# Will this change to a Trainium2 kernel pass its check?

The kernel runs 3 model parts in a row (loftr, citri, dsdec) on the 8 cores of one Trainium2 chip. It is written with Tile and Bass and kept as a source tree under src/, which a build step joins into one file. The check builds it, runs it in the instruction-level simulator with the race detector on, and compares the outputs with a reference. The source before the change passes.

## The change

~~~diff
--- a/src/citri/pair.py
+++ b/src/citri/pair.py
@@ -1,9 +1,9 @@
 from src.common import exchange
 from src.common.sections import solo
 HALF = 16
-def norm(k):
-    with solo(k, "pair", k.a.h3[:], k.a.h3p[:]):
-        exchange.to_partner(k, ((k.mark.h3, 1),), k.a.h3p[:], k.a.h3[:], k.pair.h3, k.pair.credit)
+def norm(k, more, *tensors):
+    with solo(k, "pair", k.a.h3[:], k.a.h3p[:], *tensors):
+        exchange.to_partner(k, ((k.mark.h3, 1),), k.a.h3p[:], k.a.h3[:], k.pair.h3, k.pair.credit, more)
         k.nc.gpsimd.nop().then_inc(k.mark.pair, 1)
     k.tc.no_sync_barrier()
 def parts(k, n):
--- a/src/common/exchange.py
+++ b/src/common/exchange.py
@@ -9,7 +9,7 @@
             cc.wait_inc(recv, inc, acquire=[dst])
         return cc.last_trigger
 GATHER = dict(repeat="R p f -> S p R f")
-def to_partner(k, ready, dst, src, there, credit=None):
+def to_partner(k, ready, dst, src, there, credit=None, more=None):
     pool = k.nc.gpsimd
     for arm in pool.switch_core_id(n=CHIP_ARMS):
         other = target(arm, arm.logical % 8 ^ 1)
@@ -19,4 +19,6 @@
         pool.remote_dma(dst, src, remote_sem=there, local_sem=k.sent.pair, **other)
         if credit:
             pool.remote_sem_update(remote_sem=credit, local_sem=k.sent.pair, **other)
+        if more:
+            more(arm)
 
--- a/src/common/kernel.py
+++ b/src/common/kernel.py
@@ -7,7 +7,7 @@
 RING = 8
 SMALL = "gains taps citri dsdec edge x0 x1 loftr keys values issued latent bdown"
 SECTIONS = "state dense pair gate attend project mlp final"
-MARKS = "state gate kvs qs mixs os hid3 pair y0 rows0 y0r y1r h3 parts rows1 y1 out0 out1 out2 out3"
+MARKS = "state gate kvs qs mixs os hid3 pair y0 y0r y1r h3 parts rows1 y1 out0 out1 out2 out3"
 ROWS = "y0 y1 fs"
 class Kernel:
     def __init__(self, tc, ins, outs):
--- a/src/common/rows.py
+++ b/src/common/rows.py
@@ -3,18 +3,19 @@
 def keep(k, places, own):
     for dst, src in places[0]:
         k.nc.sync.dma_start(out=dst, in_=src).then_inc(own, 16)
+def arm_sends(k, arm, places, far, sent, ready=()):
+    pool, rank = k.nc.gpsimd, arm.logical % 8
+    if rank:
+        for sem, value in ready:
+            pool.wait_ge(sem, value)
+        for dst, src in places[rank]:
+            pool.remote_dma(dst, src, remote_sem=far, local_sem=sent, **target(arm, 0))
+        pool.nop().then_inc(far, arrivals(len(places[rank])))
 def send(k, places, far, sent, ready=(), ends=()):
-    pool = k.nc.gpsimd
-    for arm in pool.switch_core_id(n=CHIP_ARMS):
-        rank = arm.logical % 8
-        if rank:
-            for sem, value in ready:
-                pool.wait_ge(sem, value)
-            for dst, src in places[rank]:
-                pool.remote_dma(dst, src, remote_sem=far, local_sem=sent, **target(arm, 0))
-            pool.nop().then_inc(far, arrivals(len(places[rank])))
-            for sem, count in ends:
-                pool.wait_ge(sem, engines(arm) * count)
+    for arm in k.nc.gpsimd.switch_core_id(n=CHIP_ARMS):
+        arm_sends(k, arm, places, far, sent, ready)
+        for sem, count in ends if arm.logical % 8 else ():
+            k.nc.gpsimd.wait_ge(sem, engines(arm) * count)
 def landed(k, every, far, count, own, mark):
     sp = k.nc.sync
     sp.clobber_nop([sp.lower_ap(every[:, :])])
--- a/src/schedule.py
+++ b/src/schedule.py
@@ -44,7 +44,7 @@
     return wait, lambda n: cache.copied(k, n, b, (bank,), before[0], alone=True)
 def second(k, n):
     a = k.a
-    with section(k, "dense", "0123", plan1.DENSE + plan2.DENSE, ("h3", 1, "h3 wuk", "4567"), ("y0r", 3, "y0r")):
+    with section(k, "dense", "0123", plan1.DENSE + plan2.DENSE, ("h3", 1, "wuk", "4567"), ("y0r", 3, "y0r h3")):
         stream.behind(k, 1)
         n = vectors.columns(k, n)
         n = mlp.bias(k, n)
@@ -79,7 +79,7 @@
     k.tc.no_sync_barrier()
     return n, [u.act - 3 + b for b in range(4)]
 def half(k, n, free):
-    with section(k, "pair", "0123", plan2.PAIR, ("gate", 3, "e2s hid2 wup wgate", "4567")):
+    with section(k, "pair", "0123", plan2.PAIR, ("gate", 3, "e2s hid2 wup wgate psend", "4567")):
         stream.behind(k, 2)
         load3.latent(k)
         n = vectors.pad(k, n, k.a.wgate)
@@ -97,7 +97,7 @@
     return n
 def third(k, n):
     a = k.a
-    with section(k, "gate", "01234567", plan3.GATE, ("kvs", 1, "kvs"), ("qs", 2, "qs"), ("y1r", 1, "y1r")):
+    with section(k, "gate", "01234567", plan3.GATE, ("kvs", 1, "kvs"), ("qs", 2, "qs y1r")):
         stream.behind(k, 3)
         stream.run(k, plan3.WUV, load3.third(k))
         n = down.own(k, n, range(6))
@@ -150,11 +150,7 @@
     state.gather(k)
     stream.release(k)
     n, free = second(k, n)
-    with solo(k, "rows0", k.y0[:, :], a.y0r[:]):
-        rows.send(k, out.places(k, k.y0), k.far.y0, k.sent.y0)
-        k.nc.gpsimd.nop().then_inc(k.mark.rows0, 1)
-    k.tc.no_sync_barrier()
-    pair.norm(k)
+    pair.norm(k, lambda arm: rows.arm_sends(k, arm, out.places(k, k.y0), k.far.y0, k.sent.y0), k.y0[:, :], a.y0r[:])
     stream.release(k)
     n = half(k, n, free)
     gate.gather(k)
@@ -165,7 +161,7 @@
     (n,) = got
     stream.release(k)
     with solo(k, "rows1", k.y1[:, :], a.y1r[:]):
-        rows.send(k, out2.places(k, k.y1), k.far.y1, k.sent.y1)
+        rows.send(k, out2.places(k, k.y1), k.far.y1, k.sent.y1, ((k.mark.y1r, 1),))
         k.nc.gpsimd.nop().then_inc(k.mark.rows1, 1)
     k.tc.no_sync_barrier()
     with solo(k, "y0", k.y0[:, :], a.y0r[:]):
~~~

## Review

The diff moves the y0 sends into pair.norm, drops the rows0 mark and changes the tuples of sections second, half and third in src/schedule.py. This look reads lines 40-119 of that file, where these three sections stand: which steps do they hold, and where are the marks of the tuples passed on?

~~~text
$ cat -n src/schedule.py | sed -n '40,119p'
40	    before = []
41	    def wait(n):
42	        before.append(n.pe)
43	        return cache.turned(k, n, b, (bank,))
44	    return wait, lambda n: cache.copied(k, n, b, (bank,), before[0], alone=True)
45	def second(k, n):
46	    a = k.a
47	    with section(k, "dense", "0123", plan1.DENSE + plan2.DENSE, ("h3", 1, "h3 wuk", "4567"), ("y0r", 3, "y0r")):
48	        stream.behind(k, 1)
49	        n = vectors.columns(k, n)
50	        n = mlp.bias(k, n)
51	        n = norm2.bias(k, n)
52	        n = conv.diagonals(k, n, range(8))
53	        n = down.begin(k, n)
54	        stream.run(k, plan3.LAT[2], [load3.cache(k, 2)])
55	        stream.run(k, plan1.WO, load.weights(k, "w_o"))
56	        stream.run(k, plan3.LAT[3], [*(load3.cache(k, b) for b in range(3, 6)), load3.keys(k)])
57	        n = cache.latents(k, n, 2, ((1, 6, 0),))
58	        consts.warm(k, 5, 16)
59	        n = state.total(k, n)
60	        n = query.mix(k, n)
61	        n = o = oproj.run(k, n)
62	        n = mlp.norm(k, n, *between(k, 3, (3, 4, 0, 0)))
63	        n = mlp.up(k, n)
64	        n = vectors.turn(k, n)
65	        n = mlp.down(k, n)
66	        stream.run(k, plan1.WMUP, load.weights(k, "w_mup", "w_mdown"))
67	        stream.run(k, plan2.WUP, load2.second(k, o.pe))
68	        down.bias(k)
69	        n, ready = conv.edges(k, n)
70	        n = conv.run(k, n, ready, lambda n: out.copy(k, out.turn(k, n), n.pe + 1, k.mark.y0r))
71	        c = n.pe
72	        n = vectors.blank(k, n)
73	        n = norm2.run(k, n, c, *between(k, 4, (4, 5, 0, 0)))
74	        k.nc.vector.wait_ge(k.dve, n.dve)
75	        k.nc.vector.nop().then_inc(k.mark.h3, 1)
76	        n = u = up.run(k, n, True)
77	        stream.run(k, plan3.WQ, load3.second(k, c))
78	        close(k, n, "dense")
79	    k.tc.no_sync_barrier()
80	    return n, [u.act - 3 + b for b in range(4)]
81	def half(k, n, free):
82	    with section(k, "pair", "0123", plan2.PAIR, ("gate", 3, "e2s hid2 wup wgate", "4567")):
83	        stream.behind(k, 2)
84	        load3.latent(k)
85	        n = vectors.pad(k, n, k.a.wgate)
86	        n = cache.keys(k, n, 4)
87	        n = cache.latents(k, n, 5, ((6, 7, 0),))
88	        before = n.act
89	        n = up.run(k, n, False, free, down.rows(k, n, before))
90	        n = n._replace(pe=n.pe + 1)
91	        n = gate.sums(k, n, k.mark.gate)
92	        m, act = n, n.act
93	        n = down.partial(k, n, range(1), act)
94	        n = gate.squeeze(k, n, k.mark.gate)
95	        n = down.partial(k, n, range(1, 8), act)
96	        close(k, n, "pair")
97	    return n
98	def third(k, n):
99	    a = k.a
100	    with section(k, "gate", "01234567", plan3.GATE, ("kvs", 1, "kvs"), ("qs", 2, "qs"), ("y1r", 1, "y1r")):
101	        stream.behind(k, 3)
102	        stream.run(k, plan3.WUV, load3.third(k))
103	        n = down.own(k, n, range(6))
104	        n = gate.excite(k, n)
105	        n = w = down.own(k, n, range(6, 8))
106	        n = gate.forward(k, n)
107	        n = f = query3.norm(k, n)
108	        n = h = down.scaled(k, n, w.pe)
109	        n = query3.project(k, n, f, k.mark.kvs)
110	        n = query3.absorb(k, n, k.mark.qs)
111	        k.nc.tensor.wait_ge(k.mark.qs, 2)
112	        n = g = down.gated(k, n, h.act)
113	        n = cache.rotary(k, n, (1, 2, 3))
114	        n = out2.turn(k, n, g.dve, k.mark.y1r)
115	        close(k, n, "gate")
116	    return n
117	def fourth(k, n):
118	    with section(k, "attend", "0123456", plan3.ATTEND, ("mixs", 1, "mixs")):
119	        stream.behind(k, 4)
~~~

The diff moves the y0 sends into pair.norm and adds a wait on k.mark.y1r before the y1 sends. This look reads lines 120-190 of src/schedule.py, where both hunks lie: in which order do the sections run after the moved sends, and who waits for y0 and y1 there?

~~~text
$ cat -n src/schedule.py | sed -n '120,190p'
120	        stream.run(k, plan3.WO, load3.fourth(k))
121	        n = p = scores.pack(k, n)
122	        n = final.blank(k, n)
123	        n = vectors.pad(k, n, k.a.wupg)
124	        k.nc.tensor.wait_ge(k.act, p.act)
125	        k.nc.tensor.wait_ge(k.dve, p.dve)
126	        n = u = scores.past(k, n, 0, range(5))
127	        n = latent.norm(k, n)
128	        n = scores.past(k, n, 1, range(2))
129	        n = m = weights.maximum(k, n._replace(dve=n.dve), 0, u.pe)
130	        n = r = latent.rotary(k, n, m.dve - 3)
131	        n = e = weights.powers(k, n, 0, m.dve)
132	        n = scores.new(k, n, r.dve)
133	        n = v = scores.past(k, n, 1, range(2, 5))
134	        n = q = weights.late(k, n, 0, n.dve)
135	        n = x = weights.maximum(k, n, 1, v.pe)
136	        n = f = weights.factors(k, n, 0, q.act)
137	        n = weights.powers(k, n, 1, x.dve)
138	        n = z = weights.late(k, n, 1, x.dve)
139	        n = weights.turn(k, n, 0, f.dve)
140	        n = g = weights.factors(k, n, 1, z.act)
141	        n = weights.turn(k, n, 1, g.dve)
142	        n = context.context(k, n)
143	        n = context.mix(k, n, k.mark.mixs)
144	        consts.warm(k, 3, 24)
145	        close(k, n, "attend")
146	    return n
147	def run(k):
148	    a = k.a
149	    n = first(k)
150	    state.gather(k)
151	    stream.release(k)
152	    n, free = second(k, n)
153	    with solo(k, "rows0", k.y0[:, :], a.y0r[:]):
154	        rows.send(k, out.places(k, k.y0), k.far.y0, k.sent.y0)
155	        k.nc.gpsimd.nop().then_inc(k.mark.rows0, 1)
156	    k.tc.no_sync_barrier()
157	    pair.norm(k)
158	    stream.release(k)
159	    n = half(k, n, free)
160	    gate.gather(k)
161	    stream.release(k)
162	    pair.parts(k, n)
163	    got = []
164	    query3.scatter(k, lambda: got.append(third(k, n)))
165	    (n,) = got
166	    stream.release(k)
167	    with solo(k, "rows1", k.y1[:, :], a.y1r[:]):
168	        rows.send(k, out2.places(k, k.y1), k.far.y1, k.sent.y1)
169	        k.nc.gpsimd.nop().then_inc(k.mark.rows1, 1)
170	    k.tc.no_sync_barrier()
171	    with solo(k, "y0", k.y0[:, :], a.y0r[:]):
172	        rows.keep(k, out.places(k, k.y0), k.own.y0)
173	        rows.landed(k, k.y0, k.far.y0, 3, (k.own.y0, 48), k.mark.y0)
174	    rows.store(k, k.y0[:, :], k.outs[0][:, :])
175	    n = fourth(k, n)
176	    with solo(k, "y1", k.y1[:, :], a.y1r[:]):
177	        rows.keep(k, out2.places(k, k.y1), k.own.y1)
178	        rows.landed(k, k.y1, k.far.y1, 2, (k.own.y1, 32), k.mark.y1)
179	    sent = oproj3.gather_mix(k)
180	    rows.store(k, k.y1[0:512, :], k.outs[1][0:512, :], sent)
181	    with section(k, "project", "34", plan3.PROJECT, ("os", 1, "os")):
182	        n = oproj3.oproj(k, n, k.mark.os)
183	        consts.warm(k, 3, 32)
184	        close(k, n, "project")
185	    oproj3.gather_o(k)
186	    stream.release(k)
187	    with section(k, "mlp", "2356", plan3.MLP, ("hid3", 1, "hid3")):
188	        stream.behind(k, 5)
189	        stream.run(k, plan3.WDOWN, load3.sixth(k))
190	        n = mlp3.norm(k, n)
~~~

The last results showed second, then the rows0 block at lines 153-156, pair.norm, half, gate.gather and third; at 100 y1r stood in a tuple with its own mark, and 171-178 hold the landed counts. src/citri/pair.py imports solo from src/common/sections.py. What do section and solo do with the tuples, their tile names, the mark counts and the bank strings?

~~~text
$ cat -n src/common/sections.py | sed -n '1,80p'
1	CLOSERS = 4
2	def section(k, name, banks, names, *ready):
3	    done = {(getattr(k.fin, name), CLOSERS): k.a.pick(names, banks)} | {(getattr(k.mark, m), value): k.a.pick(*what) for m, value, *what in ready}
4	    return k.tc.tile_critical(name=name, done=done)
5	def solo(k, mark, *tensors):
6	    return k.tc.tile_critical(name=mark, done={(getattr(k.mark, mark), 1): list(tensors)})
7	def close(k, n, name):
8	    for engine, sem, count in ((k.nc.tensor, k.pe, n.pe), (k.nc.scalar, k.act, n.act), (k.nc.vector, k.dve, n.dve), (k.nc.gpsimd, k.pool, n.pool)):
9	        engine.wait_ge(sem, count)
10	        engine.nop().then_inc(getattr(k.fin, name), 1)
~~~

The lines of src/common/sections.py showed done as a map from a mark and its count to the picked tiles and banks, so the diff moves h3 to y0r at 3 and y1r to qs at 2. The diff splits send in src/common/rows.py. Which engine runs keep and landed, on which ranks, and does either wait for a mark before reading y0r or y1r?

~~~text
$ cat -n src/common/rows.py | sed -n '1,60p'
1	from concourse import mybir
2	from src.common.cores import CHIP_ARMS, arrivals, engines, target
3	def keep(k, places, own):
4	    for dst, src in places[0]:
5	        k.nc.sync.dma_start(out=dst, in_=src).then_inc(own, 16)
6	def send(k, places, far, sent, ready=(), ends=()):
7	    pool = k.nc.gpsimd
8	    for arm in pool.switch_core_id(n=CHIP_ARMS):
9	        rank = arm.logical % 8
10	        if rank:
11	            for sem, value in ready:
12	                pool.wait_ge(sem, value)
13	            for dst, src in places[rank]:
14	                pool.remote_dma(dst, src, remote_sem=far, local_sem=sent, **target(arm, 0))
15	            pool.nop().then_inc(far, arrivals(len(places[rank])))
16	            for sem, count in ends:
17	                pool.wait_ge(sem, engines(arm) * count)
18	def landed(k, every, far, count, own, mark):
19	    sp = k.nc.sync
20	    sp.clobber_nop([sp.lower_ap(every[:, :])])
21	    for sem, value in ((far, arrivals(count)), own):
22	        sp.wait_ge(sem, value)
23	    sp.nop().then_inc(mark, 1)
24	def store(k, every, out, send=None):
25	    store = k.nc.sync.dma_start(out=out, in_=every, cond=k.nc.sync.partition_id() == 0, max_dma_last_dim=512)
26	    if send:
27	        order = mybir.DependencyInfo(mybir.DependencyClass.Sync, mybir.DependencyReason.DATA)
28	        k.tc.add_manual_dep(store.ins, send.ins.name, order, reason="behind the send")
29	    k.tc.no_sync_barrier()
~~~

Lines 3-5 of src/common/rows.py showed keep on nc.sync, with no rank test, while the ready waits of send at 10-12 stand under if rank, so rank 0 skips the new y1r wait. This grep lists y0r, y1r, rows0, rows1, psend and k.mark.qs in src: who writes y0r and y1r, and where are their marks raised?

~~~text
$ grep -rnE 'y0r|y1r|rows0|rows1|psend|mark\.qs|mark\.pair|mark\.h3|h3p|sent\.y0' src
src/citri/down.py:46:        nc.scalar.activation(out=a.psend[:, o, :], in_=out, func=AF.Identity, bias=a.vc2[:, at:at + 1]).then_inc(k.act, 1)
src/citri/plan.py:6:    "ident brow pat y0o gb2 h3p psend vc2 wdown wsq ysb wuk wukT wkv lat5 latT5 "
src/citri/up.py:9:    x, j, width = (a.h3, 0, 129) if own else (a.h3p, 1, 128)
src/citri/out.py:8:    nc.scalar.copy(a.y1r[:], a.bf(6)).then_inc(mark, 1)
src/citri/out.py:11:    return [[(every[96 + 116 * r:212 + 116 * r, :], k.a.y1r[0:116, :]), (every[12 * r:12 * r + 12, :], k.a.y1r[116:128, :])] for r in range(8)]
src/citri/pair.py:5:    with solo(k, "pair", k.a.h3[:], k.a.h3p[:]):
src/citri/pair.py:6:        exchange.to_partner(k, ((k.mark.h3, 1),), k.a.h3p[:], k.a.h3[:], k.pair.h3, k.pair.credit)
src/citri/pair.py:7:        k.nc.gpsimd.nop().then_inc(k.mark.pair, 1)
src/citri/pair.py:10:    with solo(k, "parts", k.a.psend[:], k.a.precv[:]):
src/citri/pair.py:11:        exchange.to_partner(k, ((k.pair.credit, HALF), (k.act, n.act)), k.a.precv[:], k.a.psend[:], k.pair.parts)
src/schedule.py:47:    with section(k, "dense", "0123", plan1.DENSE + plan2.DENSE, ("h3", 1, "h3 wuk", "4567"), ("y0r", 3, "y0r")):
src/schedule.py:70:        n = conv.run(k, n, ready, lambda n: out.copy(k, out.turn(k, n), n.pe + 1, k.mark.y0r))
src/schedule.py:75:        k.nc.vector.nop().then_inc(k.mark.h3, 1)
src/schedule.py:100:    with section(k, "gate", "01234567", plan3.GATE, ("kvs", 1, "kvs"), ("qs", 2, "qs"), ("y1r", 1, "y1r")):
src/schedule.py:110:        n = query3.absorb(k, n, k.mark.qs)
src/schedule.py:111:        k.nc.tensor.wait_ge(k.mark.qs, 2)
src/schedule.py:114:        n = out2.turn(k, n, g.dve, k.mark.y1r)
src/schedule.py:153:    with solo(k, "rows0", k.y0[:, :], a.y0r[:]):
src/schedule.py:154:        rows.send(k, out.places(k, k.y0), k.far.y0, k.sent.y0)
src/schedule.py:155:        k.nc.gpsimd.nop().then_inc(k.mark.rows0, 1)
src/schedule.py:167:    with solo(k, "rows1", k.y1[:, :], a.y1r[:]):
src/schedule.py:169:        k.nc.gpsimd.nop().then_inc(k.mark.rows1, 1)
src/schedule.py:171:    with solo(k, "y0", k.y0[:, :], a.y0r[:]):
src/schedule.py:176:    with solo(k, "y1", k.y1[:, :], a.y1r[:]):
src/common/arena.py:27:KEEP = [("y0c", [128, 4, 182], BF), ("y0o", [128, 4, 128], BF), ("y0r", [128, 2, 512], BF)]
src/common/arena.py:30:    ("h3", [128, 8, 129], BF), ("gb2", [128, 8], F32), ("h3p", [128, 8, 129], BF),
src/common/arena.py:33:    ("y1T", [128, 8, 128], BF), ("y1r", [128, 1024], BF),
src/common/arena.py:42:PSEND = [("psend", [128, 8, 128], BF)]
src/common/arena.py:74:    put("psend", spots["c2"][0], PSEND, 2048)
src/common/kernel.py:10:MARKS = "state gate kvs qs mixs os hid3 pair y0 rows0 y0r y1r h3 parts rows1 y1 out0 out1 out2 out3"
src/loftr/out.py:13:        k.nc.vector.tensor_copy(k.a.y0r[row:row + m, min(i, 1), :], k.a.bf(bank)[:m, at:at + 512]).then_inc(mark, 1)
src/loftr/out.py:16:    return [[(every[96 + 116 * r:212 + 116 * r, :], k.a.y0r[0:116, 0, :]), (every[12 * r:12 * r + 12, :], k.a.y0r[32:44, 1, :]),
src/loftr/out.py:17:               (every[1024 + 32 * r:1056 + 32 * r, :], k.a.y0r[0:32, 1, :])] for r in range(8)]
src/dsdec/final.py:9:    rows.send(k, places, k.far.fs, k.sent.fs, ((k.dve, n.dve),), ((k.sent.y0, 3), (k.sent.y1, 2), (k.sent.fs, 1)))
~~~

The grep named the writers: src/loftr/out.py:13 for y0r, src/citri/out.py:8 for y1r; the copies start at src/schedule.py:70 and 114 with their marks. Hazard one is keep at 177 on rank 0, since absorb at 110 and the wait at 111 stand ahead of y1r. Which lines of src/dsdec/query.py name absorb, scatter or an engine that waits?

~~~text
$ grep -rnE 'def |solo\(|wait_ge|wait_inc|then_inc|mark\.|sync\.|switch_core_id' src/dsdec/query.py
6:def norm(k, n):
8:    nc.scalar.wait_ge(k.dve, n.dve)
9:    nc.scalar.activation(out=a.x3q[:], in_=a.x3[:], func=AF.Square).then_inc(k.act, 1)
10:    nc.vector.wait_ge(k.dve, n.dve)
13:        nc.vector.tensor_tensor(a.xg[:, 8 * i:8 * i + 8, :], a.x3[:], spread(g, 2, 48), OP.mult).then_inc(k.dve, 1)
14:    nc.tensor.wait_ge(k.act, n.act + 1)
15:    product(k, a.f32(5)[:, 0:48], ((a.ones10[:], a.x3q[:, b, :]) for b in range(8))).then_inc(k.pe, 1)
16:    product(k, a.f32(0)[0:48, 0:1], ((a.x3q[:, b, :], a.ones10[:, 0:1]) for b in range(8))).then_inc(k.pe, 1)
18:        nc.scalar.wait_ge(k.pe, n.pe + i + 1)
19:        nc.scalar.activation(out=out, in_=src, func=AF.Ln, bias=a.eps[:m, 1:2]).then_inc(k.act, 1)
20:        nc.scalar.wait_ge(k.act, n.act + 2 * i + 2)
21:        nc.scalar.activation(out=out, in_=out, func=AF.Exp, scale=-0.5).then_inc(k.act, 1)
23:def project(k, n, factor, mark):
32:        ins.then_inc(k.pe, 1)
33:    nc.tensor.wait_ge(k.small.latent, 16)
34:    product(k, kv, ((a.xg[:, i, :], a.wkv[:, i, :]) for i in range(16))).then_inc(k.pe, 1)
35:    nc.vector.wait_ge(k.act, factor.act - 2)
37:        nc.vector.wait_ge(k.pe, n.pe + i + 1)
38:        nc.vector.tensor_tensor(out[:], src.rearrange("p (h t) -> p h t", h=2), spread(a.r3[0:m, :], 1, 2), OP.mult).then_inc(k.dve, 1)
39:    nc.scalar.wait_ge(k.act, factor.act)
40:    nc.scalar.wait_ge(k.pe, n.pe + 3)
41:    nc.scalar.activation(out=a.kvs[:], in_=kv, func=AF.Copy, scale=a.r3c[:, 0:1]).then_inc(mark, 1)
43:def absorb(k, n, mark):
45:    nc.tensor.wait_ge(k.act, n.act)
46:    nc.tensor.wait_ge(k.dve, n.dve - 1)
51:    ins.then_inc(k.pe, 1)
52:    nc.tensor.wait_ge(k.dve, n.dve)
53:    nc.tensor.matmul(a.f32(0)[0:64, 0:96], a.turn[:], a.qr[:].rearrange("p h t -> p (h t)"), start=True, stop=True).then_inc(k.pe, 1)
54:    nc.scalar.wait_ge(k.pe, n.pe + 1)
56:    nc.scalar.copy(qs[:, 0:8], a.f32(5)[:, 0:384].rearrange("p (i s b) -> p i s b", i=8, s=8)).then_inc(mark, 1)
57:    nc.vector.wait_ge(k.pe, n.pe + 2)
58:    nc.vector.tensor_copy(qs[0:64, 8:10], a.f32(0)[0:64, 0:96].rearrange("p (i s b) -> p i s b", i=2, s=8)).then_inc(mark, 1)
60:def scatter(k, before):
~~~

Lines 56 and 58 of src/dsdec/query.py showed the two increments of the mark that absorb is given, one each on scalar and vector; src/schedule.py:111 makes tensor wait for 2 before gated and turn. The list ends at scatter, line 60. What does scatter use, and does any of it name y1r or its mark?

~~~text
$ cat -n src/dsdec/query.py | sed -n '43,100p'
43	def absorb(k, n, mark):
44	    nc, a = k.nc, k.a
45	    nc.tensor.wait_ge(k.act, n.act)
46	    nc.tensor.wait_ge(k.dve, n.dve - 1)
47	    for c in range(4):
48	        for h in range(2):
49	            at = (2 * c + h) * 48
50	            ins = nc.tensor.matmul(a.f32(5)[:, at:at + 48], a.wukT[:, h, c * 128:c * 128 + 128], a.qn[:, h, :], start=True, stop=True)
51	    ins.then_inc(k.pe, 1)
52	    nc.tensor.wait_ge(k.dve, n.dve)
53	    nc.tensor.matmul(a.f32(0)[0:64, 0:96], a.turn[:], a.qr[:].rearrange("p h t -> p (h t)"), start=True, stop=True).then_inc(k.pe, 1)
54	    nc.scalar.wait_ge(k.pe, n.pe + 1)
55	    qs = a.qs[:].rearrange("p s i b -> p i s b")
56	    nc.scalar.copy(qs[:, 0:8], a.f32(5)[:, 0:384].rearrange("p (i s b) -> p i s b", i=8, s=8)).then_inc(mark, 1)
57	    nc.vector.wait_ge(k.pe, n.pe + 2)
58	    nc.vector.tensor_copy(qs[0:64, 8:10], a.f32(0)[0:64, 0:96].rearrange("p (i s b) -> p i s b", i=2, s=8)).then_inc(mark, 1)
59	    return n._replace(pe=n.pe + 2)
60	def scatter(k, before):
61	    exchange.broadcast(k.tc, (k.a.kvall[:], k.a.kvs[:], dict(rearrange="R (S b) c -> S b R c")),
62	                       (k.a.qall[:].rearrange("p r i b -> p r (i b)"), k.a.qs[:].rearrange("p s i b -> p (s i b)"), dict(rearrange="R p (S f) -> S p R f")), before=before)
~~~

Lines 60-62 of src/dsdec/query.py hand kvs and qs to exchange.broadcast; nothing there names y1r or its mark, and the engine is not shown. stream.behind, run and release stand in src/schedule.py between the y1r copy and the keep at 177. This grep asks which lines of src name sync or a wait on fin, and could one hold sync behind the y1r copy?

~~~text
$ grep -rnE 'nc\.sync|\.fin\b|def behind|def release|def run\(k, |clobber_nop|sp\.wait_ge|queue\.|queue =' src
src/citri/down.py:15:    k.nc.sync.dma_start(out=k.a.brow[0:1, 0:2, :].rearrange("o i c -> o (i c)"), in_=k.ins["citri_b_down0"].rearrange("(o c) -> o c", o=1)).then_inc(k.small.bdown, 16)
src/citri/norm.py:4:def run(k, n, pe, wait, filled):
src/citri/conv.py:24:def run(k, n, ready, half):
src/citri/up.py:7:def run(k, n, own, free=(), between=None):
src/citri/load.py:8:    consts.rows(k.nc.sync, k.small.taps, k.a.vr2, [k.ins["citri_taps0"]])
src/citri/load.py:9:    consts.rows(k.nc.sync, k.small.citri, k.a.vr2b, [k.ins["citri_" + v] for v in ("g_a0", "b_a0", "b_up0", "b_down0", "b_sq0", "b_ex0", "ls0")])
src/schedule.py:204:        (k.nc.sync if q % 2 else k.nc.scalar).dma_start(out=k.outs[2][:, q * 512:q * 512 + 512], in_=k.a.y2r[q][:])
src/common/sections.py:3:    done = {(getattr(k.fin, name), CLOSERS): k.a.pick(names, banks)} | {(getattr(k.mark, m), value): k.a.pick(*what) for m, value, *what in ready}
src/common/sections.py:10:        engine.nop().then_inc(getattr(k.fin, name), 1)
src/common/stream.py:2:def run(k, first, loads):
src/common/stream.py:3:    sp = k.nc.sync
src/common/stream.py:6:            sp.wait_ge(k.ring[i % RING], 16 * (i // RING))
src/common/stream.py:8:            sp.wait_ge(sem, value)
src/common/stream.py:14:def release(k):
src/common/stream.py:18:def behind(k, i):
src/common/stream.py:19:    k.nc.sync.wait_ge(k.go, i)
src/common/rows.py:5:        k.nc.sync.dma_start(out=dst, in_=src).then_inc(own, 16)
src/common/rows.py:19:    sp = k.nc.sync
src/common/rows.py:20:    sp.clobber_nop([sp.lower_ap(every[:, :])])
src/common/rows.py:22:        sp.wait_ge(sem, value)
src/common/rows.py:25:    store = k.nc.sync.dma_start(out=out, in_=every, cond=k.nc.sync.partition_id() == 0, max_dma_last_dim=512)
src/common/kernel.py:21:        self.small, self.fin, self.mark = sems("small", SMALL), sems("fin", SECTIONS), sems("mark", MARKS)
src/loftr/norm.py:40:def run(k, n):
src/loftr/load.py:11:    a, ins, sp, act = k.a, k.ins, k.nc.sync, k.nc.scalar
src/loftr/load.py:27:    sp.wait_ge(k.dve, 2)
src/loftr/load.py:31:    sp.wait_ge(k.small.values, 32)
src/loftr/oproj.py:4:def run(k, n):
src/dsdec/vectors.py:4:    a, ins, sp = k.a, k.ins, k.nc.sync
src/dsdec/load.py:13:    k.nc.sync.dma_start(out=k.a.wkv[:], in_=k.ins["dsdec_w_kv"].rearrange("(b p) c -> p b c", p=128)).then_inc(k.small.latent, 16)
~~~

The list puts sync waits in src/common/stream.py (lines 6 and 8 in run, and 19 in behind on k.go), in src/common/rows.py:22 and in src/loftr/load.py:27 and 31; none of the listed lines names y1r, while sections.py:10 raises fin. src/schedule.py:166 has release and 119-120 behind(k, 4) and run before the keep. Which engine raises k.go and after what, and which values does run make sync wait for?

~~~text
$ cat -n src/common/stream.py | sed -n '1,30p'
1	from src.common.kernel import RING
2	def run(k, first, loads):
3	    sp = k.nc.sync
4	    for i, (out, src, credits) in enumerate(loads, first):
5	        if i >= RING:
6	            sp.wait_ge(k.ring[i % RING], 16 * (i // RING))
7	        for sem, value in credits:
8	            sp.wait_ge(sem, value)
9	        sp.dma_start(out=out, in_=src).then_inc(k.ring[i % RING], 16)
10	def landed(k, i):
11	    return k.ring[i % RING], 16 * (i // RING + 1)
12	def wait(engine, k, i):
13	    engine.wait_ge(*landed(k, i))
14	def release(k):
15	    k.tc.no_sync_barrier()
16	    k.nc.gpsimd.nop().then_inc(k.go, 1)
17	    k.tc.no_sync_barrier()
18	def behind(k, i):
19	    k.nc.sync.wait_ge(k.go, i)
~~~

Lines 14-16 of src/common/stream.py showed gpsimd raising k.go by 1 with no wait before it; line 8 makes sync wait for each credit of a load. src/schedule.py:120 gives fourth the loads of load3.fourth, and 102 and 77 name load3.third and load3.second. What credits do those loads carry, and does one count work that stands behind the y1r copy?

~~~text
$ grep -rnE 'def (second|third|fourth|sixth|weights|cache|keys|latent)|credit|k\.(pe|act|dve|pool)|yield|return|mark\.' src/dsdec/load.py
1:def cache(k, b):
2:    return k.a.lat[b][:], k.ins["dsdec_lat_past"][b].rearrange("(p j) c -> p j c", p=128), ()
4:    return tile[:, :, 0:352], k.ins["dsdec_w_" + name].rearrange("(b p) c -> p b c", p=128), ()
6:    return k.a.wuv[b][:], k.ins["dsdec_w_uv"].rearrange("(b p) h e -> p b (h e)", p=128)[:, b], ()
7:def keys(k):
8:    return k.a.wuk[:], k.ins["dsdec_w_uk"].rearrange("(b p) h e -> p b h e", p=128), ()
9:def second(k, conv):
10:    return [(k.a.wq3[:], k.ins["dsdec_w_q"].rearrange("(b p) c -> p b c", p=128), ((k.pe, conv),)),
12:def latent(k):
14:def third(k):
15:    return [*(values(k, b) for b in range(4)), columns_of(k, k.a.wgate, "gate")]
16:def fourth(k):
17:    return [(k.a.wo3[:], k.ins["dsdec_w_o"].rearrange("(b p) c -> p b c", p=128), ()), columns_of(k, k.a.wupg, "up")]
18:def sixth(k):
21:    return [*((t[:, :, o, :], w[128 * o:128 * o + 128], ()) for o in range(2)), (t[0:96, :, 2, :], w[256:352], ())]
~~~

Line 17 of src/dsdec/load.py showed no credits on the load of fourth written there, and the def line of columns_of was not shown. What remains for keep on rank 0 is the fin count of the gate section, if sync waits for it and scalar's close nop orders the copy. This grep searches docs for tile_critical waits, the race detector and completion order within one engine.

~~~text
$ grep -rnE 'tile_critical|[Rr]ace detect|program order|same[- ]engine|same engine|in[- ]order|happens.before|pipelin' docs
(library or docs, not printed)
~~~

This look reads src/citri/out.py, around the y1r copy at line 8: does turn make scalar wait for the copy, or count it in n, before the close at src/schedule.py:115?

~~~text
$ cat -n src/citri/out.py | sed -n '1,20p'
1	def turn(k, n, dve, mark):
2	    nc, a = k.nc, k.a
3	    for b in range(8):
4	        nc.tensor.wait_ge(k.dve, dve - 1 + b // 4)
5	        ins = nc.tensor.transpose(a.bf(6)[:, b * 128:b * 128 + 128], a.y1T[:, b, :], a.ident[:])
6	    ins.then_inc(k.pe, 1)
7	    nc.scalar.wait_ge(k.pe, n.pe + 1)
8	    nc.scalar.copy(a.y1r[:], a.bf(6)).then_inc(mark, 1)
9	    return n._replace(pe=n.pe + 1)
10	def places(k, every):
11	    return [[(every[96 + 116 * r:212 + 116 * r, :], k.a.y1r[0:116, :]), (every[12 * r:12 * r + 12, :], k.a.y1r[116:128, :])] for r in range(8)]
~~~

No: src/citri/out.py:8 raises only the mark given to turn, line 9 returns n with only pe raised by 1, and nothing there makes scalar wait for the copy. So close does not count it and sync can reach keep on rank 0 unordered. The listing of psend at gate 3 and the Tile waits on fin stay open. What does the check report on the changed kernel?

## Verdict

1. The diff releases y1r at qs 2 instead of y1r 1, and the pool waits for y1r 1 inside arm_sends, under if rank (old src/common/rows.py:10-12).
2. src/dsdec/query.py:56 and 58 raise qs once each, on scalar and vector. src/schedule.py:111 makes tensor wait for 2 before gated, and turn writes y1r only at 114. So qs 2 does not cover the copy at src/citri/out.py:8.
3. On ranks other than 0 the pool waits for y1r 1 before it raises rows1. Rank 0 skips the wait and raises rows1 without it.
4. keep (src/common/rows.py:3-5) reads y1r on sync on each rank. Before the change, the release at y1r 1 guarded it.
5. Other orders: src/common/stream.py:16 raises go on gpsimd without waiting for the copy, and src/dsdec/load.py:17 has no credit on the w_o load; the def line of columns_of was not read. close counts k.act, but out.py:8 raises only the mark and out.py:9 raises only pe. Whether Tile makes sync wait for fin.gate is open; a nop likely does not prove the copy complete.
6. y0r: h3 and y0r now share release count 3, and the pair mark follows; this likely holds. psend is now listed at gate 3; the old to_partner call waits for k.act, but its inner lines were not read, so it is open.
7. Step 4 weighs most: on rank 0 the y1r write and the keep read are likely unordered, a data race.

Forecast: data race.

## The check

~~~text
tile_stack_loftr_citri_dsdec.py: 49 modules, 1634 lines
E   concourse.bass_interp.WorkerRaceCondition: Worker process crashed during simulation: 1 (exit code 1)
E   Worker 1 raised bass_rust.RaceCondition: Single-core race (core 0)
E   READ(timed_kernel/y1r_193) without proper synchronization with prior op WRITE(timed_kernel/y1r_193) which is Activation instruction #109, but this READ is only synchronized with Activation instructions through #108. The current op is SDMA packets on HWDGE queue of SP (qSPDynamicHW) engines 0,1,2,3 (#57 on engine 0).
E   Prior Instruction I-3554 : ACT TensorCopy wait:S[at_pe]>=93 out=[dt.bfloat16@timed_kernel/y1r_193_set:[[1024, 128], [1, 1024]]] in=[dt.bfloat16@bank6_set:[[1024, 128], [1, 1024]]]  update:S[mark_y1r]++1 layer=timed_kernel
E   Current Instruction I-4520 :  SP DMACopy wait:S[mark_qs]>=2 out=[dt.bfloat16@y1_every_set+98304:[[1024, 116], [1, 1024]]] in=[dt.bfloat16@timed_kernel/y1r_193_set:[[1024, 116], [1, 1024]]] queue=qSPDynamicHW mode=Copy oob_is_err=True cce_op=AluOpType.bypass single_packet=False ant_dge_precooked=True  update:S[own_y1]+=16 layer=timed_kernel
E   Prior WRITE AP: PhysicalAccessPattern(ap=[[1024, 128], [1, 1024]], offset=0, dtype=dt.bfloat16, dynamic_ap_info=None, memref='timed_kernel/y1r_193', memsetref='timed_kernel/y1r_193_set', shape_register=None, bass_ap=None)
E   Current READ AP: PhysicalAccessPattern(ap=[[1024, 116], [1, 1024]], offset=0, dtype=dt.bfloat16, dynamic_ap_info=None, memref='timed_kernel/y1r_193', memsetref='timed_kernel/y1r_193_set', shape_register=None, bass_ap=None)
E   Shadow view of prior WRITE:1470
E   Shadow view of current READ:1704
E   Prior Instruction Traceback:
E     File "test_sim_stack_loftr_citri_dsdec.py", line 1161, in test_tile_stack_loftr_citri_dsdec
E       _rtest()
E     File "test_sim_stack_loftr_citri_dsdec.py", line 867, in test_tile_stack_loftr_citri_dsdec
E       _ret = tile_stack_loftr_citri_dsdec_kernel(tc, ins, outs)
E     File "src/main.py:9, in tile_stack_loftr_citri_dsdec_kernel
E       schedule__run(common_kernel__Kernel(tc, ins, outs))
E     File "src/schedule.py:160, in schedule__run
E       dsdec_query__scatter(k, lambda: got.append(schedule__third(k, n)))
E     File "src/dsdec/query.py:61, in dsdec_query__scatter
E       common_exchange__broadcast(k.tc, (k.a.kvall[:], k.a.kvs[:], dict(rearrange="R (S b) c -> S b R c")),
E     File "src/common/exchange.py:6, in common_exchange__broadcast
E       before()
E     File "src/schedule.py:160, in <lambda>
E       dsdec_query__scatter(k, lambda: got.append(schedule__third(k, n)))
E     File "src/schedule.py:114, in schedule__third
E       n = citri_out__turn(k, n, g.dve, k.mark.y1r)
E     File "src/citri/out.py:8, in citri_out__turn
E       nc.scalar.copy(a.y1r[:], a.bf(6)).then_inc(mark, 1)
E   Current Instruction Traceback:
E     File "test_sim_stack_loftr_citri_dsdec.py", line 1161, in test_tile_stack_loftr_citri_dsdec
E       _rtest()
E     File "test_sim_stack_loftr_citri_dsdec.py", line 867, in test_tile_stack_loftr_citri_dsdec
E       _ret = tile_stack_loftr_citri_dsdec_kernel(tc, ins, outs)
E     File "src/main.py:9, in tile_stack_loftr_citri_dsdec_kernel
E       schedule__run(common_kernel__Kernel(tc, ins, outs))
E     File "src/schedule.py:173, in schedule__run
E       common_rows__keep(k, citri_out__places(k, k.y1), k.own.y1)
E     File "src/common/rows.py:5, in common_rows__keep
E       k.nc.sync.dma_start(out=dst, in_=src).then_inc(own, 16)
E   caused by RuntimeError: in instruction I-4520: OpDebugInfo(OpDebugInfoData { op_name: None, tensorizer_id: None, filename: Some("tile_stack_loftr_citri_dsdec.py"), lineno: Some(622), bass_funcname: Some("common_rows__keep"), kernel_name: Some("test_tile_stack_loftr_citri_dsdec:timed_kernel"), 
1 failed
~~~

## Finding the cause

The check reported a RaceCondition on core 0: the keep copy I-4520 waits for mark_qs at 2 while the scalar copy at src/citri/out.py:8 raises mark_y1r. The psend listing was open. This look reads src/common/exchange.py: do the waits of to_partner, for parts and for h3, stand on each arm before its sends?

~~~text
$ cat -n src/common/exchange.py | sed -n '1,40p'
1	from src.common.cores import CHIP_ARMS, engines, target
2	EVERY = [list(range(8))]
3	def broadcast(tc, *moves, before=None):
4	    with tc.collective(replica_groups=EVERY, shared_outs=[dst for dst, _, _ in moves], sems=len(moves)) as cc:
5	        if before:
6	            before()
7	        incs = [cc.remote_dma_broadcast_einops(dst, src, remote_sem=recv, **pattern) for (dst, src, pattern), recv in zip(moves, cc.sems)]
8	        for (dst, _, _), recv, inc in zip(moves, cc.sems, incs):
9	            cc.wait_inc(recv, inc, acquire=[dst])
10	        return cc.last_trigger
11	GATHER = dict(repeat="R p f -> S p R f")
12	def to_partner(k, ready, dst, src, there, credit=None, more=None):
13	    pool = k.nc.gpsimd
14	    for arm in pool.switch_core_id(n=CHIP_ARMS):
15	        other = target(arm, arm.logical % 8 ^ 1)
16	        assert engines(arm, arm.logical % 8 ^ 1) == 16
17	        for sem, value in ready:
18	            pool.wait_ge(sem, value)
19	        pool.remote_dma(dst, src, remote_sem=there, local_sem=k.sent.pair, **other)
20	        if credit:
21	            pool.remote_sem_update(remote_sem=credit, local_sem=k.sent.pair, **other)
22	        if more:
23	            more(arm)
~~~

Yes: lines 17-19 of src/common/exchange.py showed each ready wait on every arm ahead of the send, so parts waits for k.act at n.act and the h3 send for its mark. The psend and h3 sends thus keep their waits. Does a sync wait for the y1r mark in the y1 block order the keep read, and does any other error follow?

The message names the write of y1r by the scalar copy at src/citri/out.py:8 (I-3554, raises mark_y1r by 1) and its read by the SP DMA of keep at src/common/rows.py:5 (I-4520), whose wait is mark_qs at 2. The change to the section tuples of third in src/schedule.py moved y1r from its own mark at 1 to qs at 2, so Tile takes qs as the proof that y1r is written. qs reaches 2 in absorb, before turn starts the copy. The new wait for mark_y1r stands on gpsimd and under the rank test of arm_sends, so on core 0 nothing that the detector counts orders the sync queue behind the copy: the message says the read is synchronized with scalar instructions through #108, and the copy is #109.

~~~diff
--- a/src/schedule.py
+++ b/src/schedule.py
@@ -170,6 +170,7 @@
     rows.store(k, k.y0[:, :], k.outs[0][:, :])
     n = fourth(k, n)
     with solo(k, "y1", k.y1[:, :], a.y1r[:]):
+        k.nc.sync.wait_ge(k.mark.y1r, 1)
         rows.keep(k, out2.places(k, k.y1), k.own.y1)
         rows.landed(k, k.y1, k.far.y1, 2, (k.own.y1, 32), k.mark.y1)
     sent = oproj3.gather_mix(k)
~~~

The check likely passes: sync waits for mark_y1r at 1 before both keep copies on each core, the scalar copy that raises it depends on nothing behind that wait in the sync queue, and the y1 sends, the early qs release and the merged y0 sends stay as the change made them.

~~~text
tile_stack_loftr_citri_dsdec.py: 49 modules, 1635 lines
Relative error of output 0 in the simulator: 2.717e-03
Relative error of output 1 in the simulator: 4.004e-03
Relative error of output 2 in the simulator: 4.575e-03
1 passed
~~~

## Why

The change to third in src/schedule.py moved the release of y1r from mark_y1r at 1 to mark_qs at 2. Scalar and vector raise mark_qs in absorb (src/dsdec/query.py:56 and 58), ahead of the scalar copy at src/citri/out.py:8 that writes y1r. The added wait for mark_y1r stands on gpsimd, and rank 0 skips it. The check raised RaceCondition on core 0: the keep DMA on the SP queue, waiting for mark_qs at 2, read y1r unordered with that copy. With one sync wait for mark_y1r at 1 added before keep, the check passed.

In these versions the keep read of y1r held where mark_y1r at 1 was its release count or a sync wait before it, and failed where mark_qs at 2 was the release count without that wait.

Read before the verdict: src/schedule.py:40-119, src/schedule.py:120-190, src/common/sections.py:1-80, src/common/rows.py:1-60, src/dsdec/query.py:43-100, src/common/stream.py:1-30, src/citri/out.py:1-20.
